# Will this change to a Trainium2 kernel pass its check?

The kernel runs 3 model parts in a row (ast, owsm, falcon3) on the 8 cores of one Trainium2 chip. It is written with Tile and Bass and kept as a source tree under src/, which a build step joins into one file. The check builds it, runs it in the instruction-level simulator with the race detector on, and compares the outputs with a reference. The source before the change passes.

## The change

~~~diff
--- a/src/ast/layer.py
+++ b/src/ast/layer.py
@@ -1,3 +1,4 @@
+from src.common.exchange import ALL
 from src.ast import config as cfg
 from src.ast import enter
 from src.common import attention, exchange, fold, local, mlp, norm, project, residual, stream, warm
@@ -55,7 +56,7 @@
         mix = mixes[c][:].rearrange("p (s t) -> p s t", s=8)
         exchange.scatter(k, e + 2 + c, (t.mixg0, t.mixg1)[c][:], mix, "R p S t -> S p R t")
     for i in (2, 3, 6, 7):
-        k.act.wait_ge(s.sent[i], 16 * layer)
+        k.act.wait_ge(s.sent[i], ALL * layer)
     attention.attention(k, t.bias[:, at:at + 1], 10 * layer, 2 * layer + 2, 4 * layer + 4, layer + 1,
                         lambda i: mixes[i // 3][:, i % 3 * 128:i % 3 * 128 + 128], {3: lambda: send(0), 5: lambda: send(1)})
 def mix_out(k, layer, c, tiles):
@@ -70,11 +71,11 @@
     stream.landed(k, k.pe, *cfg.O[layer])
     k.pe.wait_ge(s.mix, 5 * layer + 5)
     before()
-    k.pe.wait_ge(s.arr[e + 2], 16)
+    k.pe.wait_ge(s.arr[e + 2], ALL)
     mix_out(k, layer, 0, range(0, 6))
     residual.add(k, 0, cfg.TILES, 7, 4 * layer + 1, 4 * layer + 1)
     center(k, layer, 0, 1)
-    k.pe.wait_ge(s.arr[e + 3], 16)
+    k.pe.wait_ge(s.arr[e + 3], ALL)
     mix_out(k, layer, 1, range(0, 3))
     scale(k, layer, 0, 1)
     mix_out(k, layer, 1, range(3, 6))
@@ -98,8 +99,8 @@
         k.pe.wait_ge(s.norm[1], 14 * layer + 14)
         k.pe.wait_ge(s.fin, (7, 11)[layer])
         for engine in (k.act, k.dve):
-            engine.wait_ge(s.sent[2], 16 * layer + 16)
-            engine.wait_ge(s.sent[3], 16 * layer + 16)
+            engine.wait_ge(s.sent[2], ALL * layer + ALL)
+            engine.wait_ge(s.sent[3], ALL * layer + ALL)
     else:
         k.act.preload_act_table_set(EXP_SET)
     mlp.down(k, c, getattr(t, f"a{layer}_down"), cfg.TILES, cfg.HIDDEN, 6 * layer + 3 * c + 3, 12 * layer)
--- a/src/common/exchange.py
+++ b/src/common/exchange.py
@@ -1,14 +1,18 @@
 from concourse.replica_groups import get_dma_mask_from_physical, logical_to_physical_core_id
+PARTS = 4
+ALL = PARTS * 16
 ENGINES = 8
 def gather(k, e, dst, src, pattern):
-    k.pool.remote_dma_broadcast_einops(dst, src, k.s.arr[e], k.s.sent[e % 8], repeat=pattern)
+    for i in range(PARTS):
+        k.pool.remote_dma_broadcast_einops(dst[i::PARTS], src[i::PARTS], k.s.arr[e], k.s.sent[e % 8], repeat=pattern)
 def scatter(k, e, dst, src, pattern):
-    k.pool.remote_dma_broadcast_einops(dst, src, k.s.arr[e], k.s.sent[e % 8], rearrange=pattern)
+    for i in range(PARTS):
+        k.pool.remote_dma_broadcast_einops(dst[i::PARTS], src[i::PARTS], k.s.arr[e], k.s.sent[e % 8], rearrange=pattern)
 def to_first(k, e, dst, src, done):
     for arm in k.pool.switch_core_id():
         rank = arm.logical % 8
         first = logical_to_physical_core_id(arm.logical - rank, arm.node_id_4)
         reach = get_dma_mask_from_physical(int(arm) % 128, first)
-        engines = [b for b in range(16) if reach >> b & 1][:ENGINES]
+        engines = [b for b in range(16) if reach >> b & 1][-ENGINES:]
         k.pool.remote_dma(dst(rank), src, k.s.arr[e], done, pid=first % 8, routing_id=arm.pa.rid, dma_engine_mask=sum(1 << b for b in engines))
 
--- a/src/common/mlp.py
+++ b/src/common/mlp.py
@@ -1,10 +1,11 @@
+from src.common.exchange import ALL
 from src.common import exchange
 from src.common.kit import AF, COLS, FIRST, WIDTH, blocks
 UP = (2, 3, 4)
 RING = (5, 6, 7, 0, 1)
 def up(k, c, w, g, tiles, hidden, func, bias, e, u0):
     t, s = k.t, k.s
-    k.pe.wait_ge(s.arr[e], 16)
+    k.pe.wait_ge(s.arr[e], ALL)
     for h in range(hidden):
         for f in range(tiles):
             mm = k.pe.matmul(t.ps[:, UP[h], 0:COLS[c]], w[:, f, h * 128:(h + 1) * 128], g[:, :, f, :], start=f == 0, stop=f == tiles - 1)
@@ -44,7 +45,7 @@
 def sums(k, c, tiles, bank, e):
     t, s = k.t, k.s
     width = tiles * WIDTH[c]
-    k.pe.wait_ge(s.arr[e], 16)
+    k.pe.wait_ge(s.arr[e], ALL)
     for r in range(8):
         mm = k.pe.matmul(t.ps[:, bank, 0:width], t.ident[:], (t.pdst0, t.pdst1)[c][:, r, 0:width], start=r == 0, stop=r == 7)
     mm.then_inc(s.acc, 1)
--- a/src/common/norm.py
+++ b/src/common/norm.py
@@ -1,3 +1,4 @@
+from src.common.exchange import ALL
 from src.common import exchange
 from src.common.kit import AF, OP, WIDTH, bcast, own
 STEPS = 7
@@ -35,7 +36,7 @@
     k.act.activation(rstd, log, AF.Exp, scale=-0.5).then_inc(s.norm[c], 1)
     k.dve.wait_ge(s.norm[c], n0 + 6)
     if before is not None:
-        k.dve.wait_ge(s.sent[before % 8], 16 * (before // 8 + 1))
+        k.dve.wait_ge(s.sent[before % 8], ALL * (before // 8 + 1))
     k.dve.tensor_tensor(n[:], d, bcast(rstd, 1, tiles), OP.mult).then_inc(s.norm[c], 1)
     k.pool.wait_ge(s.norm[c], n0 + STEPS)
     exchange.gather(k, e, g[:].rearrange("p r f t -> p r (f t)"), n[:].rearrange("p f t -> p (f t)"), "R p c -> S p R c")
--- a/src/common/project.py
+++ b/src/common/project.py
@@ -1,8 +1,9 @@
+from src.common.exchange import ALL
 from src.common.arena import half_words
 from src.common.kit import AF, AT, COLS, FIRST, OP, OWN, WIDTH, blocks, spread
 def project(k, c, w, g, tiles, banks, bias, e, j0, k0, reverse=False):
     t, s = k.t, k.s
-    k.pe.wait_ge(s.arr[e], 16)
+    k.pe.wait_ge(s.arr[e], ALL)
     for part in range(3):
         for f in range(tiles):
             mm = k.pe.matmul(t.ps[:, banks[part], 0:COLS[c]], w[:, f, part * 128:(part + 1) * 128], g[:, :, f, :],
--- a/src/falcon3/down.py
+++ b/src/falcon3/down.py
@@ -1,3 +1,4 @@
+from src.common.exchange import ALL
 from src.common import exchange, stream
 from src.common.arena import half_words
 from src.common.kit import AF, OP
@@ -28,7 +29,7 @@
     exchange.scatter(k, cfg.SUMS + half, t.f_dst[:, half, :, :], t.f_src[:, 8 * half:8 * half + 8, :], "R p S t -> S p R t")
 def finish(k, half):
     t, s = k.t, k.s
-    k.pe.wait_ge(s.arr[cfg.SUMS + half], 16)
+    k.pe.wait_ge(s.arr[cfg.SUMS + half], ALL)
     for r in range(8):
         mm = k.pe.matmul(t.ps[:, 2 + half, 0:N], t.ident[:], t.f_dst[:, half, r, :], start=r == 0, stop=r == 7)
     mm.then_inc(s.fsum, 1)
--- a/src/falcon3/enter.py
+++ b/src/falcon3/enter.py
@@ -1,3 +1,4 @@
+from src.common.exchange import ALL
 from src.common import exchange
 from src.common.kit import AF, OP, bcast
 from src.falcon3 import config as cfg
@@ -19,7 +20,7 @@
     exchange.scatter(k, cfg.PART, k.t.f_got[:], k.t.f_part[:], "R p S t -> S p R t")
 def gather(k):
     t, s = k.t, k.s
-    k.pe.wait_ge(s.arr[cfg.PART], 16)
+    k.pe.wait_ge(s.arr[cfg.PART], ALL)
     for r in range(8):
         mm = k.pe.matmul(t.ps[:, BANK, 0:N], t.ident[:], t.f_got[:, r, :], start=r == 0, stop=r == 7)
     mm.then_inc(s.fr, 1)
@@ -29,11 +30,11 @@
     exchange.gather(k, cfg.INPUT, t.f_y[:], t.f_tile[:], "R p t -> S p R t")
 def gain(k):
     t, s = k.t, k.s
-    k.dve.wait_ge(s.arr[cfg.INPUT], 16)
+    k.dve.wait_ge(s.arr[cfg.INPUT], ALL)
     for half in range(2):
         col = t.vec2[:, owsm.F3_G + 8 * half:owsm.F3_G + 8 * half + 8]
         k.dve.tensor_tensor(t.f_h[:, 8 * half:8 * half + 8, :], t.f_y[:], bcast(col, 2, N), OP.mult).then_inc(s.fx, 1)
-    k.act.wait_ge(s.arr[cfg.INPUT], 16)
+    k.act.wait_ge(s.arr[cfg.INPUT], ALL)
     k.act.activation(t.f_sq[:], t.f_y[:], AF.Square).then_inc(s.fq, 1)
 def factor(k):
     t, s = k.t, k.s
--- a/src/owsm/att.py
+++ b/src/owsm/att.py
@@ -1,3 +1,4 @@
+from src.common.exchange import ALL
 from src.common import exchange, local
 from src.common.kit import OP, bcast, windows
 from src.owsm import config as cfg
@@ -7,7 +8,7 @@
     exchange.scatter(k, cfg.MIX, k.t.mixg[:], windows(k.t.mixs[:], 80, WIDE), "R p S t -> S p R t")
 def output(k, r):
     t, s = k.t, k.s
-    k.pe.wait_ge(s.arr[cfg.MIX], 16)
+    k.pe.wait_ge(s.arr[cfg.MIX], ALL)
     local.product(k, t.o_o, t.mixg, 8, range(4 * r, 4 * r + 4), WIDE, BANKS[r], 4 * r).then_inc(s.at, 1)
     ps = t.ps[:, BANKS[r], 0:4 * WIDE].rearrange("p (f t) -> p f t", t=WIDE)
     out, own = t.pair[:, 4 * r:4 * r + 4, :], t.vec1[:, cfg.B_O + 4 * r:cfg.B_O + 4 * r + 4]
--- a/src/owsm/branch.py
+++ b/src/owsm/branch.py
@@ -1,3 +1,4 @@
+from src.common.exchange import ALL
 from src.common import exchange
 from src.common.kit import AF, COLS, OP, bcast, blocks, spread, windows
 from src.owsm import config as cfg
@@ -6,7 +7,7 @@
 def inputs(k, c):
     t, s = k.t, k.s
     banks, g = ((6, 7), (3, 4))[c], (t.og0, t.og1)[c]
-    k.pe.wait_ge(s.arr[cfg.NORM + c], 16)
+    k.pe.wait_ge(s.arr[cfg.NORM + c], ALL)
     for j in range(2):
         for f in range(cfg.TILES):
             mm = k.pe.matmul(t.ps[:, banks[j], 0:COLS[c]], t.o_in[:, f, j * 128:(j + 1) * 128], g[:, :, f, :],
@@ -28,7 +29,7 @@
     t, s = k.t, k.s
     total = t.ps[:, BANK, 0:WIDE]
     for j in range(2):
-        k.pe.wait_ge(s.arr[cfg.BRANCH + j], 16)
+        k.pe.wait_ge(s.arr[cfg.BRANCH + j], ALL)
     for f in range(8):
         mm = k.pe.matmul(total, t.ones[:], _gate(t)[:, f, :], start=f == 0, stop=f == 7)
     mm.then_inc(s.gs, 1)
--- a/src/owsm/layer.py
+++ b/src/owsm/layer.py
@@ -1,3 +1,4 @@
+from src.common.exchange import ALL
 from src.common import attention, mlp, norm, outlet, project, residual, stream, warm
 from src.common.kit import AF, EXP_SET, OP, own
 from src.falcon3 import config as f3_cfg
@@ -15,7 +16,7 @@
     k.dve.tensor_tensor(own(t.xb[:, 6:8, :], c), got[:, 0:2, :], own(t.x[:, 0:2, :], c), OP.add).then_inc(s.xb, 1)
 def first_norm(k, c):
     t = k.t
-    k.dve.wait_ge(k.s.sent[5], 32)
+    k.dve.wait_ge(k.s.sent[5], 2 * ALL)
     norm.center(k, c, cfg.TILES, (4, 5)[c], cfg.NORM0, 9 + c, 8, t.xb)
     norm.scale(k, c, cfg.TILES, (4, 5)[c], cfg.NORM0, t.eps[:, 0:1], (t.on0, t.on1)[c], (t.og0, t.og1)[c], cfg.NORM + c, 12 + c)
 def projections(k):
@@ -80,7 +81,7 @@
     if c == 0:
         k.pe.wait_ge(s.norm[1], cfg.NORM0 + 14)
         for engine in (k.act, k.dve):
-            engine.wait_ge(s.sent[cfg.MIX % 8], 16 * (cfg.MIX // 8 + 1))
+            engine.wait_ge(s.sent[cfg.MIX % 8], ALL * (cfg.MIX // 8 + 1))
     mlp.down(k, c, t.o_mdown, cfg.TILES, cfg.HIDDEN, cfg.UP + 2 * c + 2, cfg.DOWN)
     k.dve.wait_ge(s.da, cfg.DOWN // 2 + 4 * c + 4)
     k.dve.wait_ge(s.dd, cfg.DOWN // 2 + 4 * c + 4)
@@ -106,7 +107,7 @@
     warm.warm(k, 6, 12)
     setup.merge_diagonals(k)
     projections(k)
-    k.pool.wait_ge(s.arr[cfg.BRANCH + 1], 16)
+    k.pool.wait_ge(s.arr[cfg.BRANCH + 1], ALL)
     outlet.send(k, 6, 16, 0, lambda r: k.y0[80 * r:80 * r + 80, :])
     attend(k)
 def rest(k):
@@ -130,7 +131,7 @@
     k.act.preload_act_table_set(EXP_SET)
     f3.gather(k)
 def send_sums(k):
-    k.pool.wait_ge(k.s.arr[f3_cfg.INPUT], 16)
+    k.pool.wait_ge(k.s.arr[f3_cfg.INPUT], ALL)
     for c in range(2):
         mlp.send(k, c, cfg.TILES, cfg.DOWN, cfg.SUMS + c)
 def output(k):
--- a/src/owsm/setup.py
+++ b/src/owsm/setup.py
@@ -1,3 +1,4 @@
+from src.common.exchange import ALL
 from src.common import fold, stream, vectors
 from src.common.kit import OP
 from src.owsm import config as cfg
@@ -42,8 +43,8 @@
     op.then_inc(k.s.dg, 1)
 def pads(k):
     t, s, pool = k.t, k.s, k.pool
-    pool.wait_ge(s.sent[6], 32)
-    pool.wait_ge(s.sent[7], 32)
+    pool.wait_ge(s.sent[6], 2 * ALL)
+    pool.wait_ge(s.sent[7], 2 * ALL)
     pool.memset(t.bsrc[:, :, 0:3], 0.0)
     pool.memset(t.bsrc[:, :, 643:646], 0.0)
     pool.memset(t.mixs[:, 0:1], 0.0)
--- a/src/schedule.py
+++ b/src/schedule.py
@@ -1,5 +1,6 @@
 from types import SimpleNamespace
 from src import traffic
+from src.common.exchange import ALL
 from src.ast import config as ast_cfg
 from src.ast import enter as ast_enter
 from src.ast import layer as ast_layer
@@ -90,7 +91,7 @@
     for half in range(2):
         f3_down.finish(k, half)
     for i in range(8):
-        k.pool.wait_ge(s.sent[i], (64, 80, 64, 48, 64, 64, 48, 64)[i])
+        k.pool.wait_ge(s.sent[i], ALL * (4, 5, 4, 3, 4, 4, 3, 4)[i])
     k.pool.wait_ge(s.out, 2 * exchange.ENGINES)
 def sections(k):
     every = lambda *names: arena.touched(k.t, *names)
@@ -135,7 +136,7 @@
     with tc.tile_critical(name="down", done={(s.end[4], 4): done[4]}):
         finish(k)
         for e in (32, 33):
-            k.sp.wait_ge(s.arr[e], 16)
+            k.sp.wait_ge(s.arr[e], ALL)
         end_section(k, 4)
     tc.no_sync_barrier()
     for half in range(2):
--- a/src/traffic.py
+++ b/src/traffic.py
@@ -1,3 +1,4 @@
+from src.common.exchange import ALL
 from src.ast import plan as ast_plan
 from src.common import outlet, stream
 from src.falcon3 import plan as f3_plan
@@ -6,23 +7,23 @@
     sp, s = k.sp, k.s
     first, second, owsm = ast_plan.loads(k, 0), ast_plan.loads(k, 1), owsm_plan.loads(k)
     nxt = stream.issue(k, ast_plan.x_load(k) + first[0:5], 0)
-    sp.wait_ge(s.arr[1], 16)
+    sp.wait_ge(s.arr[1], ALL)
     nxt = stream.issue(k, first[5:12], nxt)
     sp.wait_ge(s.pick, 1)
     nxt = stream.issue(k, second[0:5] + owsm_plan.early(k), nxt)
-    sp.wait_ge(s.arr[5], 16)
+    sp.wait_ge(s.arr[5], ALL)
     stream.issue_rows(k, sp, owsm_plan.rows(k, pid))
     nxt = stream.issue(k, second[5:8], nxt)
-    sp.wait_ge(s.arr[9], 16)
+    sp.wait_ge(s.arr[9], ALL)
     nxt = stream.issue(k, second[8:12] + owsm[0:11], nxt)
-    sp.wait_ge(s.arr[13], 16)
+    sp.wait_ge(s.arr[13], ALL)
     return stream.issue(k, owsm[11:19], nxt)
 def branches(k, nxt, pid):
     sp, s = k.sp, k.s
     loads = owsm_plan.loads(k)
-    sp.wait_ge(s.arr[18], 16)
+    sp.wait_ge(s.arr[18], ALL)
     nxt = stream.issue(k, loads[19:27], nxt)
-    sp.wait_ge(s.arr[20], 16)
+    sp.wait_ge(s.arr[20], ALL)
     nxt = stream.issue(k, loads[27:35] + f3_plan.gate_up(k, 0, 6), nxt)
     outlet.arrived(k, 16, pid)
     return nxt
@@ -30,10 +31,10 @@
     sp, s = k.sp, k.s
     sp.wait_ge(s.at, 2)
     nxt = stream.issue(k, f3_plan.gate_up(k, 6, 9), nxt)
-    sp.wait_ge(s.arr[24], 16)
+    sp.wait_ge(s.arr[24], ALL)
     return stream.issue(k, f3_plan.gate_up(k, 9, 16), nxt)
 def gates(k, nxt, pid):
-    k.sp.wait_ge(k.s.arr[29], 16)
+    k.sp.wait_ge(k.s.arr[29], ALL)
     stream.issue(k, f3_plan.down(k), nxt)
     outlet.arrived(k, 27, pid)
 
~~~

## Review

The change splits each broadcast into four and raises the counts awaited that were 16 to 64. This look asks which lines of src/ wait on or name the semaphores arr and sent, so that any wait left at 16 shows.

~~~text
$ grep -rnE '\barr\b|\bsent\b' src
src/traffic.py:9:    sp.wait_ge(s.arr[1], 16)
src/traffic.py:13:    sp.wait_ge(s.arr[5], 16)
src/traffic.py:16:    sp.wait_ge(s.arr[9], 16)
src/traffic.py:18:    sp.wait_ge(s.arr[13], 16)
src/traffic.py:23:    sp.wait_ge(s.arr[18], 16)
src/traffic.py:25:    sp.wait_ge(s.arr[20], 16)
src/traffic.py:33:    sp.wait_ge(s.arr[24], 16)
src/traffic.py:36:    k.sp.wait_ge(k.s.arr[29], 16)
src/schedule.py:93:        k.pool.wait_ge(s.sent[i], (64, 80, 64, 48, 64, 64, 48, 64)[i])
src/schedule.py:138:            k.sp.wait_ge(s.arr[e], 16)
src/common/norm.py:38:        k.dve.wait_ge(s.sent[before % 8], 16 * (before // 8 + 1))
src/common/mlp.py:7:    k.pe.wait_ge(s.arr[e], 16)
src/common/mlp.py:47:    k.pe.wait_ge(s.arr[e], 16)
src/common/project.py:5:    k.pe.wait_ge(s.arr[e], 16)
src/common/outlet.py:18:    k.sp.wait_ge(k.s.arr[e], (7 - pid) // 7 * 8 * exchange.ENGINES)
src/common/exchange.py:4:    k.pool.remote_dma_broadcast_einops(dst, src, k.s.arr[e], k.s.sent[e % 8], repeat=pattern)
src/common/exchange.py:6:    k.pool.remote_dma_broadcast_einops(dst, src, k.s.arr[e], k.s.sent[e % 8], rearrange=pattern)
src/common/exchange.py:13:        k.pool.remote_dma(dst(rank), src, k.s.arr[e], done, pid=first % 8, routing_id=arm.pa.rid, dma_engine_mask=sum(1 << b for b in engines))
src/common/sems.py:70:    s.sent = [tc.alloc_semaphore(f"sent{i}") for i in range(8)]
src/common/sems.py:73:    s.arr = [tc.alloc_semaphore(f"arrive{i}", fresh=True) for i in range(arrivals)]
src/owsm/att.py:10:    k.pe.wait_ge(s.arr[cfg.MIX], 16)
src/owsm/layer.py:18:    k.dve.wait_ge(k.s.sent[5], 32)
src/owsm/layer.py:83:            engine.wait_ge(s.sent[cfg.MIX % 8], 16 * (cfg.MIX // 8 + 1))
src/owsm/layer.py:109:    k.pool.wait_ge(s.arr[cfg.BRANCH + 1], 16)
src/owsm/layer.py:133:    k.pool.wait_ge(k.s.arr[f3_cfg.INPUT], 16)
src/owsm/setup.py:45:    pool.wait_ge(s.sent[6], 32)
src/owsm/setup.py:46:    pool.wait_ge(s.sent[7], 32)
src/owsm/branch.py:9:    k.pe.wait_ge(s.arr[cfg.NORM + c], 16)
src/owsm/branch.py:31:        k.pe.wait_ge(s.arr[cfg.BRANCH + j], 16)
src/ast/layer.py:58:        k.act.wait_ge(s.sent[i], 16 * layer)
src/ast/layer.py:73:    k.pe.wait_ge(s.arr[e + 2], 16)
src/ast/layer.py:77:    k.pe.wait_ge(s.arr[e + 3], 16)
src/ast/layer.py:101:            engine.wait_ge(s.sent[2], 16 * layer + 16)
src/ast/layer.py:102:            engine.wait_ge(s.sent[3], 16 * layer + 16)
src/falcon3/down.py:31:    k.pe.wait_ge(s.arr[cfg.SUMS + half], 16)
src/falcon3/enter.py:22:    k.pe.wait_ge(s.arr[cfg.PART], 16)
src/falcon3/enter.py:32:    k.dve.wait_ge(s.arr[cfg.INPUT], 16)
src/falcon3/enter.py:36:    k.act.wait_ge(s.arr[cfg.INPUT], 16)
~~~

That list shows every line awaiting arr or sent; the diff changes all of them except line 18 of src/common/outlet.py, which counts to_first. The same list holds line 13 of src/common/exchange.py, the send inside to_first, without the callers of to_first. This look asks where gather, scatter and to_first are called, and with which exchange numbers and shapes.

~~~text
$ grep -rnE 'exchange\.|outlet\.|\.sent|ENGINES' src
src/traffic.py:27:    outlet.arrived(k, 16, pid)
src/traffic.py:38:    outlet.arrived(k, 27, pid)
src/schedule.py:93:        k.pool.wait_ge(s.sent[i], (64, 80, 64, 48, 64, 64, 48, 64)[i])
src/schedule.py:94:    k.pool.wait_ge(s.out, 2 * exchange.ENGINES)
src/schedule.py:125:    outlet.store(k, outs[0], lambda r: k.y0[80 * r:80 * r + 80, :], pid_sp)
src/schedule.py:134:    outlet.store(k, outs[1], lambda r: t.y_all[0:80, r, :], pid_sp)
src/common/norm.py:38:        k.dve.wait_ge(s.sent[before % 8], 16 * (before // 8 + 1))
src/common/norm.py:41:    exchange.gather(k, e, g[:].rearrange("p r f t -> p r (f t)"), n[:].rearrange("p f t -> p (f t)"), "R p c -> S p R c")
src/common/mlp.py:43:    exchange.scatter(k, e, (t.pdst0, t.pdst1)[c][:, :, 0:width], (t.psrc0, t.psrc1)[c][:, :, 0:width], "R p S c -> S p R c")
src/common/outlet.py:12:    k.act.wait_ge(s.out, exchange.ENGINES * i)
src/common/outlet.py:16:    exchange.to_first(k, e, dst, k.t.yrow[0:OWN, 0:tiles * 128], k.s.out)
src/common/outlet.py:18:    k.sp.wait_ge(k.s.arr[e], (7 - pid) // 7 * 8 * exchange.ENGINES)
src/common/exchange.py:2:ENGINES = 8
src/common/exchange.py:4:    k.pool.remote_dma_broadcast_einops(dst, src, k.s.arr[e], k.s.sent[e % 8], repeat=pattern)
src/common/exchange.py:6:    k.pool.remote_dma_broadcast_einops(dst, src, k.s.arr[e], k.s.sent[e % 8], rearrange=pattern)
src/common/exchange.py:12:        engines = [b for b in range(16) if reach >> b & 1][:ENGINES]
src/common/sems.py:70:    s.sent = [tc.alloc_semaphore(f"sent{i}") for i in range(8)]
src/owsm/att.py:7:    exchange.scatter(k, cfg.MIX, k.t.mixg[:], windows(k.t.mixs[:], 80, WIDE), "R p S t -> S p R t")
src/owsm/layer.py:18:    k.dve.wait_ge(k.s.sent[5], 32)
src/owsm/layer.py:83:            engine.wait_ge(s.sent[cfg.MIX % 8], 16 * (cfg.MIX // 8 + 1))
src/owsm/layer.py:99:    outlet.rows(k, 6, 6, cfg.XB, 1, 0)
src/owsm/layer.py:110:    outlet.send(k, 6, 16, 0, lambda r: k.y0[80 * r:80 * r + 80, :])
src/owsm/layer.py:137:    outlet.rows(k, cfg.TILES, 7, cfg.XB + 4, 2, 1)
src/owsm/layer.py:138:    outlet.send(k, cfg.TILES, 27, 1, lambda r: k.t.y_all[0:80, r, :])
src/owsm/setup.py:45:    pool.wait_ge(s.sent[6], 32)
src/owsm/setup.py:46:    pool.wait_ge(s.sent[7], 32)
src/owsm/branch.py:24:        exchange.scatter(k, cfg.BRANCH + j, t.bdst[:, :, j, :], windows(t.bsrc[:, j, :], 80, WIDE), "R p S c -> S p R c")
src/ast/layer.py:56:        exchange.scatter(k, e + 2 + c, (t.mixg0, t.mixg1)[c][:], mix, "R p S t -> S p R t")
src/ast/layer.py:58:        k.act.wait_ge(s.sent[i], 16 * layer)
src/ast/layer.py:101:            engine.wait_ge(s.sent[2], 16 * layer + 16)
src/ast/layer.py:102:            engine.wait_ge(s.sent[3], 16 * layer + 16)
src/falcon3/down.py:28:    exchange.scatter(k, cfg.SUMS + half, t.f_dst[:, half, :, :], t.f_src[:, 8 * half:8 * half + 8, :], "R p S t -> S p R t")
src/falcon3/down.py:43:    exchange.gather(k, cfg.OUT + half, t.f_all[0:N, :, half, :], t.f_row[0:N, half, :], "R p c -> S p R c")
src/falcon3/enter.py:19:    exchange.scatter(k, cfg.PART, k.t.f_got[:], k.t.f_part[:], "R p S t -> S p R t")
src/falcon3/enter.py:29:    exchange.gather(k, cfg.INPUT, t.f_y[:], t.f_tile[:], "R p t -> S p R t")
~~~

The hazards are arr or sent met early by other increments, strided partition slices, queue space for four times the broadcasts, and the other engines of to_first. The calls in src/ hold two to_first sends, through src/common/outlet.py, whose line 18 awaits 8 times ENGINES on the first core alone. This look asks where to_first is called, what its send reads, and what waits precede each send.

~~~text
$ cat -n src/common/outlet.py | sed -n '1,40p'
1	from src.common import exchange
2	from src.common.arena import half_words
3	from src.common.kit import AF, OWN
4	def rows(k, tiles, bank, x0, n0, i):
5	    t, s = k.t, k.s
6	    ps = half_words(t, bank)[0:OWN, 0:tiles * 128]
7	    k.pe.wait_ge(s.xb, x0)
8	    for f in range(tiles):
9	        mm = k.pe.transpose(ps[:, f * 128:(f + 1) * 128], t.xb[:, f, :], t.ident[:])
10	    mm.then_inc(s.turn, 1)
11	    k.act.wait_ge(s.turn, n0 + 1)
12	    k.act.wait_ge(s.out, exchange.ENGINES * i)
13	    k.act.activation(t.yrow[0:OWN, 0:tiles * 128], ps, AF.Copy).then_inc(s.row, 1)
14	def send(k, tiles, e, i, dst):
15	    k.pool.wait_ge(k.s.row, i + 1)
16	    exchange.to_first(k, e, dst, k.t.yrow[0:OWN, 0:tiles * 128], k.s.out)
17	def arrived(k, e, pid):
18	    k.sp.wait_ge(k.s.arr[e], (7 - pid) // 7 * 8 * exchange.ENGINES)
19	def store(k, out, rows, pid):
20	    k.tc.no_sync_barrier()
21	    for r in range(8):
22	        k.sp.dma_start(out=out[OWN * r:OWN * r + OWN, :], in_=rows(r), max_dma_last_dim=2048, cond=pid == 0)
23	    k.tc.no_sync_barrier()
~~~

outlet.py gave to_first's reads of yrow. This look asks where the libraries compute a send's increment.

~~~text
$ grep -rnE 'remote_sem_inc|partition (step|stride)|strict_dest|class MultiPartitionAP|def from_ap' lib/concourse
(library or docs, not printed)
~~~

The search pointed to lib/concourse/mybir.pyi lines 1175 to 1192 on the increment. The change puts 24 partitions in a part if N is 96 and 32 if a tile has 128. This look asks which lines of src/ set N, OWN, WIDE, and the exchange numbers in the configs.

~~~text
$ grep -rnE '^(N|OWN|WIDE|WIDTH|COLS|FIRST|NORM|NORM0|UP|DOWN|MIX|BRANCH|PART|INPUT|SUMS|OUT|ARRIVALS|XB|TILES|HIDDEN|PRJ)\b.*=|def windows|E0|8 \* layer|e = ' src
src/schedule.py:15:ARRIVALS = 34
src/schedule.py:116:    done = sections(k)
src/common/kit.py:5:OWN = 80
src/common/kit.py:6:WIDTH = (48, 32)
src/common/kit.py:8:COLS = (384, 256)
src/common/kit.py:9:FIRST = (0, 384)
src/common/kit.py:18:    shape = list(ap.shape)
src/common/kit.py:21:def windows(ap, step, width):
src/common/mlp.py:3:UP = (2, 3, 4)
src/common/attention.py:87:        turned, mixed, tile = step - 2, step - 3, step // 2 - 2
src/owsm/att.py:4:WIDE = 82
src/owsm/config.py:1:TILES = 8
src/owsm/config.py:2:HIDDEN = 2
src/owsm/config.py:9:NORM, BRANCH, MIX, NORM_M, SUMS = 17, 19, 21, 23, 25
src/owsm/config.py:12:NORM0 = 28
src/owsm/config.py:14:PRJ, QIN, KIN, VIN = 12, 4, 8, 2
src/owsm/config.py:16:UP, DOWN = 12, 24
src/owsm/plan.py:24:    mine = flags[bass.ds(pid, 1), :]
src/owsm/conv.py:5:WIDE = 82
src/owsm/branch.py:5:WIDE = 86
src/ast/config.py:2:TILES = 6
src/ast/config.py:3:HIDDEN = 3
src/ast/layer.py:31:    e = cfg.EXCHANGES * layer + 4 * half + c
src/ast/layer.py:50:    e = cfg.EXCHANGES * layer
src/ast/layer.py:69:    e = cfg.EXCHANGES * layer
src/build.py:46:        self.tree = ast.parse(self.text, str(path_of(name)))
src/build.py:75:        module, there, line = self.names[name]
src/build.py:111:            line = self.text.split("\n")[n.lineno - 1].encode()
src/build.py:121:            mine = bound(body) | {x.arg for x in args}
src/build.py:133:            mine = {x.id for g in n.generators for x in ast.walk(g.target) if isinstance(x, ast.Name)}
src/build.py:192:    out, where = ['"""Built by src/build.py from the modules under src/: edit those."""', "from __future__ import annotations"], []
src/falcon3/gates.py:5:N = cfg.ROWS
src/falcon3/down.py:5:N = cfg.ROWS
src/falcon3/config.py:2:TILES = 16
src/falcon3/config.py:5:DOWN, LOADS = 32, 48
src/falcon3/config.py:6:PART, INPUT, SUMS, OUT = 28, 29, 30, 32
src/falcon3/enter.py:5:N = cfg.ROWS
~~~

The configs put the exchanges at 17 to 33 beside those of the first two layers. Which conditions does lib/concourse/mybir.pyi, to which the search pointed at line 1175, give for the increment of one broadcast?

~~~text
$ cat -n lib/concourse/mybir.pyi | sed -n '1135,1200p'
(library or docs, not printed)
~~~

lib/concourse/mybir.pyi showed strides and two dimensions besides a contiguous run, and increment constants per peer. Lines 15 to 25 of src/common/kit.py hold windows, whose view is now sliced with a step. Which lines there and elsewhere define windows and set the values of EXCHANGES and ROWS?

~~~text
$ grep -rnE '\b(ALL|PARTS|EXCHANGES|ROWS)\b|windows|bass\.AP\(|before=|\.scale\(' src
src/schedule.py:49:    vectors.to_columns(k, k.t.rows0, ast_cfg.ROWS, 3, k.t.vec0, k.t.vec0b, 0)
src/common/kit.py:21:def windows(ap, step, width):
src/common/kit.py:23:    return bass.AP(ap.tensor, ap.offset, head + [[step, CORES], [1, width]])
src/owsm/att.py:2:from src.common.kit import OP, bcast, windows
src/owsm/att.py:7:    exchange.scatter(k, cfg.MIX, k.t.mixg[:], windows(k.t.mixs[:], 80, WIDE), "R p S t -> S p R t")
src/owsm/layer.py:20:    norm.scale(k, c, cfg.TILES, (4, 5)[c], cfg.NORM0, t.eps[:, 0:1], (t.on0, t.on1)[c], (t.og0, t.og1)[c], cfg.NORM + c, 12 + c)
src/owsm/layer.py:73:    norm.scale(k, c, cfg.TILES, (6, 7)[c], cfg.NORM0 + 7, t.eps[:, 0:1], (t.on0, t.on1)[c], (t.og0, t.og1)[c], cfg.NORM_M + c, cfg.NORM + c)
src/owsm/plan.py:25:    out.append((t.edge[:], bass.AP(mine.tensor, mine.offset, [[0, 128], [1, 4]])))
src/owsm/plan.py:38:        out.append((t.hank[:, h, :], bass.AP(row.tensor, row.offset, [[1, 128], [1, 1152]])))
src/owsm/branch.py:2:from src.common.kit import AF, COLS, OP, bcast, blocks, spread, windows
src/owsm/branch.py:24:        exchange.scatter(k, cfg.BRANCH + j, t.bdst[:, :, j, :], windows(t.bsrc[:, j, :], 80, WIDE), "R p S c -> S p R c")
src/ast/config.py:4:EXCHANGES = 8
src/ast/config.py:5:G_A, B_A, B_O, G_M, B_M, B_DOWN, B_UP, B_Q, ROWS = 0, 12, 24, 36, 48, 60, 72, 78, 84
src/ast/layer.py:8:    return getattr(t, f"a{layer}_qkv"), t.vec0[:, g:g + 6], t.vec0[:, cfg.B_Q + layer:cfg.ROWS:2], t.bias[:, at:at + 3]
src/ast/layer.py:31:    e = cfg.EXCHANGES * layer + 4 * half + c
src/ast/layer.py:32:    norm.scale(k, c, cfg.TILES, (4, 5)[c] if half == 0 else (6, 1)[c], 14 * layer + 7 * half, t.eps[:, 0:1],
src/ast/layer.py:47:                    cfg.EXCHANGES * layer + c, 6 * layer, 4 * layer)
src/ast/layer.py:50:    e = cfg.EXCHANGES * layer
src/ast/layer.py:69:    e = cfg.EXCHANGES * layer
src/ast/layer.py:95:           cfg.EXCHANGES * layer + 4 + c, 6 * layer + 3 * c)
src/ast/layer.py:106:    mlp.send(k, c, cfg.TILES, 12 * layer, cfg.EXCHANGES * layer + 6 + c)
src/ast/layer.py:108:    mlp.sums(k, c, cfg.TILES, (2, 3)[c], cfg.EXCHANGES * layer + 6 + c)
src/falcon3/gates.py:5:N = cfg.ROWS
src/falcon3/down.py:5:N = cfg.ROWS
src/falcon3/config.py:1:ROWS = 96
src/falcon3/enter.py:5:N = cfg.ROWS
~~~

The search showed windows as a plain bass.AP and ROWS as 96 in falcon3. The engines of to_first change, so ordering of y_all against earlier tenants of its memory must be seen. Where are y_all and yrow placed in src/common/arena.py?

~~~text
$ grep -rnE 'y_all|yrow|f_tile|f_row|f_all|\bf_y\b' src
src/schedule.py:103:              "yrow", "a0_*", "a1_*", "on*", "og*", "mixs", "bsrc", "diag", "hank", "o_qkv", "o_in", "o_mup", "o_mdown", "o_o", "o_out"),
src/schedule.py:104:        every(*small, *heads, "edge", "bmask", "vec2", "yrow", "og*", "mixs", "mixg", "bsrc", "bdst", "cg", "gu", "gated", "pair", "gstat", "wpair",
src/schedule.py:107:              "f_gu*", "f_part", "f_got", "f_tile", "f_y"),
src/schedule.py:108:        every("ident", "ones", "vec2", "eps", "ps", "x", "xb", "pdst*", "psrc*", "yrow", "f_y", "f_h", "f_sq", "f_log", "f_rms", "f_gate", "f_act", "f_up", "f_hid",
src/schedule.py:109:              "f_gu*", "f_down", "y_all"),
src/schedule.py:110:        every("ident", "ps", "f_hid", "f_down", "f_tile", "f_src", "f_dst", "f_fin", "f_row", "f_all"),
src/schedule.py:134:    outlet.store(k, outs[1], lambda r: t.y_all[0:80, r, :], pid_sp)
src/schedule.py:143:        k.sp.dma_start(out=out, in_=t.f_all[0:96, :, half, :])
src/common/arena.py:52:    "yrow": (BRANCH + 10464, [1024], BF16),
src/common/arena.py:78:    "f_tile": (BRANCH + 3072, [96], BF16),
src/common/arena.py:79:    "f_y": (GATHER, [8, 96], BF16),
src/common/arena.py:91:    "f_row": (BRANCH + 23040, [2, 128], BF16),
src/common/arena.py:92:    "f_all": (BRANCH + 23552, [8, 2, 128], BF16),
src/common/arena.py:93:    "y_all": (W_AST, [8, 1024], BF16),
src/common/outlet.py:13:    k.act.activation(t.yrow[0:OWN, 0:tiles * 128], ps, AF.Copy).then_inc(s.row, 1)
src/common/outlet.py:16:    exchange.to_first(k, e, dst, k.t.yrow[0:OWN, 0:tiles * 128], k.s.out)
src/owsm/layer.py:138:    outlet.send(k, cfg.TILES, 27, 1, lambda r: k.t.y_all[0:80, r, :])
src/falcon3/down.py:36:    k.dve.tensor_tensor(t.f_fin[:, half, :], t.ps[:, 2 + half, 0:N], t.f_tile[:], OP.add).then_inc(s.ff, 1)
src/falcon3/down.py:41:    k.dve.tensor_copy(out=t.f_row[0:N, half, :], in_=ps).then_inc(s.fo, 1)
src/falcon3/down.py:43:    exchange.gather(k, cfg.OUT + half, t.f_all[0:N, :, half, :], t.f_row[0:N, half, :], "R p c -> S p R c")
src/falcon3/enter.py:27:    k.dve.tensor_copy(out=t.f_tile[:], in_=t.ps[:, BANK, 0:N]).then_inc(s.fr, 1)
src/falcon3/enter.py:29:    exchange.gather(k, cfg.INPUT, t.f_y[:], t.f_tile[:], "R p t -> S p R t")
src/falcon3/enter.py:35:        k.dve.tensor_tensor(t.f_h[:, 8 * half:8 * half + 8, :], t.f_y[:], bcast(col, 2, N), OP.mult).then_inc(s.fx, 1)
src/falcon3/enter.py:37:    k.act.activation(t.f_sq[:], t.f_y[:], AF.Square).then_inc(s.fq, 1)
~~~

y_all lies at W_AST, without a tenant list shown. Which lines of the libraries limit the stride fields of a broadcast, or say which shapes encode?

~~~text
$ grep -rnE '(src|dst)_stride_[ijds]|einops_encodes|contiguous_bytes|dim_[ij]\b|does not encode|encodable' lib/concourse
(library or docs, not printed)
~~~

That search showed field names but no stride limit, and pointed to lib/concourse/bass_core_rust.pyi line 556 on descriptors per ring. What do the lines around it say of how many descriptors a word puts on a ring, and of any limit?

~~~text
$ cat -n lib/concourse/bass_core_rust.pyi | sed -n '535,600p'
(library or docs, not printed)
~~~

The last lines name a limit on descriptors for one ring but print no value, so they do not show whether four words per exchange fit. The run is to show whether strides, ring space and the other engines hold.

## Verdict

1. The change replaces each broadcast in src/common/exchange.py with four over partitions i::4 and makes to_first use the last eight reachable engines.
2. Early wait: the grep over src/ for arr and sent shows each waiting line. The diff multiplies all of them by four except src/common/outlet.py line 18, which counts to_first on arr 16 and 27. src/owsm/config.py line 9 and src/falcon3/config.py line 6 place the numbers around 16 and 27, so no broadcast was seen to share these two.
3. Increment: lib/concourse/mybir.pyi lists constants per peer, and the old waits took 16 per exchange. Four parts likely give 64, which is ALL; ROWS 96 splits into four times 24.
4. Shared sent counts: src/schedule.py line 93 scales each final count by four, so the sum still needs each part. Earlier waits keep their places and scale alike; an overtaking increment was likely excluded as before, but this is not closed by lines.
5. Data race between interleaved parts: their partitions are disjoint. How the detector treats partition strides stays open.
6. Refusal or ring overflow: stride encoding and HOSTGEN_MAX_DESCS_PER_BLOCK have no printed values. Rows to move stay the same, so likely little is added; open, and the risk that weighs most.
7. to_first keeps a subset of reach and its waits on out in outlet.py line 12; whether order relied on the first engines, and who else lies at W_AST, stay open. The changed kernel likely passes.

Forecast: passes.

## The check

~~~text
tile_stack_ast_owsm_falcon3.py: 36 modules, 1534 lines
Relative error of output 0 in the simulator: 4.131e-03
Relative error of output 1 in the simulator: 5.190e-03
Relative error of output 2 in the simulator: 6.160e-03
1 passed
~~~

## What the pass rests on

The run passed with relative errors of 4.131e-03, 5.190e-03 and 6.160e-03, so strides and engines were accepted. The wait in src/common/project.py is a candidate for what the pass rests on. What does the PE engine await there before reading g, and what else could order it?

~~~text
$ cat -n src/common/project.py | sed -n '1,40p'
1	from src.common.exchange import ALL
2	from src.common.arena import half_words
3	from src.common.kit import AF, AT, COLS, FIRST, OP, OWN, WIDTH, blocks, spread
4	def project(k, c, w, g, tiles, banks, bias, e, j0, k0, reverse=False):
5	    t, s = k.t, k.s
6	    k.pe.wait_ge(s.arr[e], ALL)
7	    for part in range(3):
8	        for f in range(tiles):
9	            mm = k.pe.matmul(t.ps[:, banks[part], 0:COLS[c]], w[:, f, part * 128:(part + 1) * 128], g[:, :, f, :],
10	                             start=f == 0, stop=f == tiles - 1)
11	        mm.then_inc(s.prj, 1)
12	    k.dve.wait_ge(s.prj, j0 + 3 * c + 1)
13	    q, got = t.q[:, FIRST[c]:FIRST[c] + COLS[c]], t.ps[:, banks[0], 0:COLS[c]]
14	    if reverse:
15	        lo = OWN - AT[c] - WIDTH[c]
16	        q, got = t.q[:].rearrange("p (r t) -> p r t", t=OWN)[:, :, lo:lo + WIDTH[c]], blocks(got[:, ::-1], c)
17	    k.dve.tensor_scalar(q, got, bias[:, 0:1], 0.125, OP.add, OP.mult).then_inc(s.qin, 1)
18	    k.act.wait_ge(s.prj, j0 + 3 * c + 2)
19	    k.act.activation(spread(t.k[:], c), blocks(t.ps[:, banks[1], 0:COLS[c]], c), AF.Identity, bias=bias[:, 1:2]).then_inc(s.kin, 1)
20	    k.act.wait_ge(s.prj, j0 + 3 * c + 3)
21	    k.act.activation(spread(t.vt[:], c), blocks(t.ps[:, banks[2], 0:COLS[c]], c), AF.Copy).then_inc(s.kin, 1)
22	def turn_v(k, bank, k0, v0):
23	    t, s = k.t, k.s
24	    ps = half_words(t, bank)[:, 0:640]
25	    k.pe.wait_ge(s.kin, k0 + 4)
26	    for i in range(5):
27	        mm = k.pe.transpose(ps[:, i * 128:(i + 1) * 128], t.vt[:, i * 128:(i + 1) * 128], t.ident[:])
28	    mm.then_inc(s.vturn, 1)
29	    k.dve.wait_ge(s.vturn, v0 + 1)
30	    k.dve.tensor_copy(out=t.v[:].rearrange("p i f -> p (i f)"), in_=ps).then_inc(s.vin, 1)
~~~

The same wait is reached from src/ast/layer.py, whose line 47 before the change names the exchange number. What stands ahead on PE in the first two layers before the projection, and does anything else await all four parts there?

~~~text
$ cat -n src/ast/layer.py | sed -n '24,90p'
24	def pick(k, layer, pid):
25	    stream.landed(k, k.dve, *cfg.QKV[layer])
26	    enter.pick(k, layer, pid)
27	def center(k, layer, c, half):
28	    at = 4 * layer + 2 * half + c + 1
29	    norm.center(k, c, cfg.TILES, (4, 5)[c] if half == 0 else (6, 1)[c], 14 * layer + 7 * half, at, at)
30	def scale(k, layer, c, half):
31	    t = k.t
32	    e = cfg.EXCHANGES * layer + 4 * half + c
33	    norm.scale(k, c, cfg.TILES, (4, 5)[c] if half == 0 else (6, 1)[c], 14 * layer + 7 * half, t.eps[:, 0:1],
34	               (t.an0, t.an1)[c], (t.ag0, t.ag1)[c], e, e - 4 if e >= 4 else None)
35	def carry(k, layer, half):
36	    at = (cfg.B_O, cfg.B_DOWN)[half] + 6 * layer
37	    for c in range(2):
38	        norm.carry(k, c, cfg.TILES, 14 * layer + 7 * half, k.t.vec0[:, at:at + 6])
39	def project_chunk(k, layer, c):
40	    t, s = k.t, k.s
41	    at = cfg.bias_col(layer, 0)
42	    if c == 0:
43	        k.pe.wait_ge(s.fin, 4 * layer + 2)
44	        warm.warm(k, 6, (9, 13)[layer])
45	    elif layer == 0:
46	        k.pe.wait_ge(s.fin, 1)
47	    project.project(k, c, getattr(t, f"a{layer}_qkv"), (t.ag0, t.ag1)[c], cfg.TILES, ((6, 7, 0), (1, 2, 3))[c], t.bias[:, at:at + 3],
48	                    cfg.EXCHANGES * layer + c, 6 * layer, 4 * layer)
49	def attend(k, layer):
50	    t, s = k.t, k.s
51	    e = cfg.EXCHANGES * layer
52	    at = cfg.bias_col(layer, 2)
53	    project.turn_v(k, 4, 4 * layer, layer)
54	    mixes = (t.mixs0, t.mixs1)
55	    def send(c):
56	        mix = mixes[c][:].rearrange("p (s t) -> p s t", s=8)
57	        exchange.scatter(k, e + 2 + c, (t.mixg0, t.mixg1)[c][:], mix, "R p S t -> S p R t")
58	    for i in (2, 3, 6, 7):
59	        k.act.wait_ge(s.sent[i], ALL * layer)
60	    attention.attention(k, t.bias[:, at:at + 1], 10 * layer, 2 * layer + 2, 4 * layer + 4, layer + 1,
61	                        lambda i: mixes[i // 3][:, i % 3 * 128:i % 3 * 128 + 128], {3: lambda: send(0), 5: lambda: send(1)})
62	def mix_out(k, layer, c, tiles):
63	    t, s = k.t, k.s
64	    got, width = (t.mixg0, t.mixg1)[c], (48, 32)[c]
65	    mm = local.product(k, getattr(t, f"a{layer}_o"), got, 8, tiles, width, (7, 0)[c])
66	    if cfg.TILES - 1 in tiles:
67	        mm.then_inc(s.acc, 1)
68	def between(k, layer, before, beside):
69	    s = k.s
70	    e = cfg.EXCHANGES * layer
71	    stream.landed(k, k.pe, *cfg.O[layer])
72	    k.pe.wait_ge(s.mix, 5 * layer + 5)
73	    before()
74	    k.pe.wait_ge(s.arr[e + 2], ALL)
75	    mix_out(k, layer, 0, range(0, 6))
76	    residual.add(k, 0, cfg.TILES, 7, 4 * layer + 1, 4 * layer + 1)
77	    center(k, layer, 0, 1)
78	    k.pe.wait_ge(s.arr[e + 3], ALL)
79	    mix_out(k, layer, 1, range(0, 3))
80	    scale(k, layer, 0, 1)
81	    mix_out(k, layer, 1, range(3, 6))
82	    residual.add(k, 1, cfg.TILES, 0, 4 * layer + 2, 4 * layer + 2)
83	    center(k, layer, 1, 1)
84	    k.pe.wait_ge(s.res, 4 * layer + 3)
85	    beside()
86	    scale(k, layer, 1, 1)
87	    carry(k, layer, 1)
88	    k.act.preload_act_table(AF.Gelu_apprx_tanh)
89	def feed_chunk(k, layer, c):
90	    t, s = k.t, k.s
~~~

These lines answer that PE awaits arr at line 6 of src/common/project.py, directly before matmul reads g; src/ast/layer.py lines 43 to 46 put waits on fin ahead, which count no arrivals. This run is to show whether the full count of four parts is what makes that read safe.

The count ALL at line 6 of src/common/project.py makes PE wait until each of the four partition parts has come from every core before the matmul reads g. With 16 in its place, any increments of the four parts can satisfy the wait, so this wait no longer orders the rest of the writes into g before the read. The race detector should likely stop the run with a SemaphoreRace on an arrive semaphore, because different increments can meet the wait; failing that, a data race on the gathered tile is the next likely outcome.

~~~diff
--- a/src/common/project.py
+++ b/src/common/project.py
@@ -3,7 +3,7 @@
 from src.common.kit import AF, AT, COLS, FIRST, OP, OWN, WIDTH, blocks, spread
 def project(k, c, w, g, tiles, banks, bias, e, j0, k0, reverse=False):
     t, s = k.t, k.s
-    k.pe.wait_ge(s.arr[e], ALL)
+    k.pe.wait_ge(s.arr[e], 16)
     for part in range(3):
         for f in range(tiles):
             mm = k.pe.matmul(t.ps[:, banks[part], 0:COLS[c]], w[:, f, part * 128:(part + 1) * 128], g[:, :, f, :],
~~~

The build should succeed and the simulator run should fail with a semaphore race: PE's wait for 16 on an arrive semaphore of the first layer, at line 6 of src/common/project.py, can likely be met by different increments.

~~~text
tile_stack_ast_owsm_falcon3.py: 36 modules, 1534 lines
E   concourse.bass_interp.WorkerRaceCondition: Worker process crashed during simulation: 3 (exit code 1)
E   Worker 3 raised bass_rust.SemaphoreRace: PE (I-479) waits for semaphore $191 arrive0 >= 16, which can be met by core 2 (I-389) (incremented it to 2), core 2 (I-390) (incremented it to 4), core 2 (I-391) (incremented it to 6), core 2 (I-392) (incremented it to 8), core 4 (I-389) (incremented it to 10), core 1 (I-389) (incremented it to 12), core 5 (I-389) (incremented it to 14), core 4 (I-390) (incremented it to 16) and also by core 7 (I-389) (incremented it to 50), core 7 (I-390) (incremented it to 52), core 7 (I-391) (incremented it to 54), core 7 (I-392) (incremented it to 56), core 0 (I-389) (incremented it to 58), core 0 (I-390) (incremented it to 60), core 0 (I-391) (incremented it to 62), core 0 (I-392) (incremented it to 64): on hardware the wait may pass after either.
1 failed
~~~

## Why

In src/common/exchange.py, gather and scatter issue four broadcasts per exchange, and the diff raises the waits on arr and sent for these exchanges fourfold. At line 6 of src/common/project.py, PE waits for arr[e] to reach ALL, 64, before the matmul reads g. The changed kernel passed. With 16 in that line alone, the run ended in a SemaphoreRace on arrive0: increments to 16 from cores 2, 4, 1 and 5 could meet the wait, and so could those to 64 from cores 7 and 0. That isolates the count in this line; the sent counts, the strided partitions and the engines of to_first were not tried separately. In these runs, PE's wait in project.py held when its count equalled the exchange's full total of arrivals, and failed when it was a quarter of that total.

Read before the verdict: src/common/outlet.py:1-40, lib/concourse/mybir.pyi:1135-1200, lib/concourse/bass_core_rust.pyi:535-600.
